# Will this change to a Trainium2 kernel pass its check?

The kernel runs 3 model parts in a row (tinystar, lstm, stablelm) on the 8 cores of one Trainium2 chip. It is written with Tile and Bass and kept as a source tree under src/, which a build step joins into one file. The check builds it, runs it in the instruction-level simulator with the race detector on, and compares the outputs with a reference. The source before the change passes.

## The change

~~~diff
--- a/src/tinystar/load.py
+++ b/src/tinystar/load.py
@@ -27,18 +27,16 @@
     for h, name in enumerate(("b_o", "b_down")):
         load(p.rows[l][0:1, h * D:(h + 1) * D], ins["tinystar_" + name][l:l + 1, :])
     s.done(lane, p.rows[l], p.other16[l])
-def first_columns(s, arena, c, p, l, bank, lane):
+def first_columns(s, arena, c, p, l, bank):
     nc = s.lanes.nc
     n = HEADS + 1
     ps = arena.bank16(bank)[:, 0:n]
-    s.pe.wait(lane, lane.n)
     k = s.pe.mark(nc.tensor.transpose(ps, p.vrows[l][:], c.ident[0:n, 0:n]))
     s.done(s.pe, p.vrows[l])
-    s.dve.wait(lane, lane.n)
     s.dve.mark(nc.vector.tensor_copy(p.vec[l][:, 0:G_M], p.vec16[l][:]))
     s.dve.wait(s.pe, k)
     s.dve.mark(nc.vector.tensor_scalar(p.vec[l][:, B_Q:B_KV], ps[:, 0:HEADS], SCALE, None, Alu.mult))
-    s.dve.mark(nc.vector.tensor_copy(p.vec[l][:, B_KV:B_KV + 1], ps[:, HEADS:n]))
+    s.give(bank, s.dve, s.dve.mark(nc.vector.tensor_copy(p.vec[l][:, B_KV:B_KV + 1], ps[:, HEADS:n])))
     s.done(s.dve, p.vec[l], p.vec16[l])
 def other_columns(s, p, l):
     s.dve.mark(s.lanes.nc.vector.tensor_copy(p.vec[l][:, G_M:B_Q], p.other16[l][:]))
@@ -49,7 +47,7 @@
     down = ins["tinystar_w_down"][l, :, :].rearrange("(b p k) n -> b p k n", p=P, k=KT)
     w_o = ins["tinystar_w_o"][l, :, :].rearrange("(u k e) n -> u e k n", u=2, e=E)
     run = RUN if l else LONG
-    loads = [p.slots.load(view("tinystar_w_q"), run), p.slots.halves(w_o[0], w_o[1], run)]
+    loads = [p.slots.load(view("tinystar_w_q")), p.slots.halves(w_o[0], w_o[1], run)]
     return loads + [p.slots.load(up[:, :, b * D:(b + 1) * D], run) for b in range(BLOCKS)] + [p.slots.load(down[b], run) for b in range(BLOCKS)]
 def loads(ins, p, l):
     return [key_value_weights(ins, p, l), *blocks(ins, p, l)]
--- a/src/tinystar/project.py
+++ b/src/tinystar/project.py
@@ -2,6 +2,7 @@
 from src.common.order import Section
 from src.common.types import P, Act, Alu
 from src.common.warm import warm
+from src.tinystar import load
 from src.tinystar.config import B_A, B_KV, B_Q, E, G_A, KT, PARTS, PER, ROWS, SCALE
 Q_BANKS = (4, 5, 1, 2, 3, 6)
 def round_off(s, p):
@@ -10,14 +11,17 @@
     s.dve.mark(s.lanes.nc.vector.tensor_tensor(low[:], p.x32[:], high[:], Alu.subtract))
     s.done(s.act, high, p.x32)
     s.done(s.dve, *p.x, p.x32)
-def normed(s, arena, c, p, l, gain, bias, x):
+def normed(s, arena, c, p, l, gain, bias, x, columns=None):
     vec = p.vec[l]
     ready = max(norm.centre(s, p.xn[:, part], x[:, part], p) for part in PARTS)
-    tiles = []
-    for h, (lane, ks) in enumerate(((s.dve, range(4)), (s.act, range(4, KT)))):
+    tiles, halves = [], ((s.dve, range(4)), (s.act, range(4, KT)))
+    ends = [norm.turn(s, c, 6 + h, arena.bank16(6 + h), [p.xn[:, k::KT] for k in ks], ready) for h, (_, ks) in enumerate(halves)]
+    if columns:
+        columns()
+        s.act.wait(s.dve, s.dve.n)
+    for h, (lane, ks) in enumerate(halves):
         ps = arena.bank16(6 + h)
-        n = norm.turn(s, c, 6 + h, ps, [p.xn[:, k::KT] for k in ks], ready)
-        lane.wait(s.pe, n)
+        lane.wait(s.pe, ends[h])
         for i, k in enumerate(ks):
             out = norm.scale(s, lane, p.ht[:, k, :], ps[:, i * P:(i + 1) * P], vec[:, gain + k:gain + k + 1], vec[:, bias + k:bias + k + 1])
             tiles.append((lane, out))
@@ -59,7 +63,8 @@
     norm.power(lanes, c, p)
     with Section(lanes, f"project{l}") as s:
         x = p.x32 if l else p.tokens
-        tiles = normed(s, arena, c, p, l, G_A, B_A, x)
+        columns = None if l else lambda: load.first_columns(s, arena, c, p, 0, 4)
+        tiles = normed(s, arena, c, p, l, G_A, B_A, x, columns)
         s.done(s.dve, p.mv, p.xn, x)
         keys_values(s, arena, p, l, tiles)
         s.done(s.pe, p.xn, c.ident)
--- a/src/tinystar/start.py
+++ b/src/tinystar/start.py
@@ -40,9 +40,7 @@
         s.done(s.pe, p.qt)
         norm.stats(s, [p.tokens[:, part] for part in PARTS], p, EPS)
         s.done(s.dve, p.tokens)
-        load.first_columns(s, arena, c, p, 0, 4, vectors)
-        s.done(s.pe, arena.pairs[2], c.ident)
-        s.done(s.dve, arena.pairs[2])
+        s.done(s.pe, c.ident)
         load.other_vectors(s, ins, p, 0, others)
         load.first_vectors(s, ins, p, 1, others)
         load.other_vectors(s, ins, p, 1, others)
@@ -55,9 +53,7 @@
     with Section(lanes, "vectors") as s:
         load.other_columns(s, p, 0)
         load.other_columns(s, p, 1)
-        load.first_columns(s, arena, c, p, 1, 5, Arrived())
+        load.first_columns(s, arena, c, p, 1, 5)
         s.done(s.pe, arena.pairs[2], c.ident)
         s.done(s.dve, arena.pairs[2])
-class Arrived:
-    n = 0
 
~~~

## Review

The change moves the first_columns work of layer 0 from the start section into normed and drops the vectors lane waits. This look asks what src/tinystar/start.py holds around the section that loaded those vectors.

~~~text
$ cat -n src/tinystar/start.py | sed -n '1,65p'
1	from src.common import moves, norm
2	from src.common.order import Section
3	from src.common.types import F32, P, Alu
4	from src.common.warm import warm
5	from src.tinystar import load
6	from src.tinystar.config import E, EPS, NEG, PARTS, ROWS
7	def gaps(nc, gap):
8	    for g in range(P // ROWS):
9	        nc.gpsimd.iota(gap[ROWS * g:ROWS * (g + 1), :], [[-128, 2], [-1, 8], [-8, 16]], base=0, channel_multiplier=8,
10	                       allow_small_or_imprecise_dtypes=True)
11	def rows_beyond(s, p):
12	    nc = s.lanes.nc
13	    s.dve.mark(nc.vector.memset(p.qt[E:P, :, :], 0.0))
14	    s.dve.mark(nc.vector.memset(p.kt[E:P, :, :], 1.0))
15	    s.dve.mark(nc.vector.memset(p.vt[:, :, E:], 1.0))
16	    s.done(s.dve, p.qt, p.kt, p.vt)
17	def masks(s, arena, c, p, gap):
18	    nc = s.lanes.nc
19	    s.dve.mark(nc.vector.tensor_scalar(gap[:], gap[:], c.core[:, 0:1], 0.0, Alu.add, Alu.is_ge))
20	    s.dve.wait_self()
21	    n = s.dve.mark(nc.vector.tensor_scalar(p.mask[:], gap[:], 1.0, -NEG, Alu.subtract, Alu.mult))
22	    s.pe.wait(s.dve, n)
23	    ps = arena.bank16(6)[:, 0:2 * P]
24	    n = moves.turn(s, c, ps, [p.mask[:, j * P:(j + 1) * P] for j in range(2)])
25	    moves.copy_after(s, s.act, p.maskt[:].rearrange("p j n -> p (j n)"), ps, (s.pe, n))
26	    s.done(s.dve, gap, p.mask, c.core)
27	    s.done(s.act, p.maskt, arena.pairs[3])
28	    s.done(s.pe, arena.pairs[3])
29	def run(lanes, arena, c, p, stream, ins, vectors, others):
30	    nc = lanes.nc
31	    gap = arena.region("act", skip=36 * 1024).take("gap", [P, 2 * P], F32)
32	    gaps(nc, gap)
33	    with Section(lanes, "start") as s:
34	        load.first_vectors(s, ins, p, 0, vectors, nc.scalar)
35	        stream.pump(s, 2)
36	        c.load_core(s)
37	        rows_beyond(s, p)
38	        s.pe.wait(s.dve, s.dve.n - 2)
39	        warm(s, arena, 0, c.ident[E:P, :], p.qt[E:P, 0, :], 8)
40	        s.done(s.pe, p.qt)
41	        norm.stats(s, [p.tokens[:, part] for part in PARTS], p, EPS)
42	        s.done(s.dve, p.tokens)
43	        load.first_columns(s, arena, c, p, 0, 4, vectors)
44	        s.done(s.pe, arena.pairs[2], c.ident)
45	        s.done(s.dve, arena.pairs[2])
46	        load.other_vectors(s, ins, p, 0, others)
47	        load.first_vectors(s, ins, p, 1, others)
48	        load.other_vectors(s, ins, p, 1, others)
49	    return gap
50	def later(lanes, arena, c, p, gap):
51	    with Section(lanes, "masks") as s:
52	        masks(s, arena, c, p, gap)
53	        s.done(s.pe, p.mask, c.ident)
54	def second_vectors(lanes, arena, c, p):
55	    with Section(lanes, "vectors") as s:
56	        load.other_columns(s, p, 0)
57	        load.other_columns(s, p, 1)
58	        load.first_columns(s, arena, c, p, 1, 5, Arrived())
59	        s.done(s.pe, arena.pairs[2], c.ident)
60	        s.done(s.dve, arena.pairs[2])
61	class Arrived:
62	    n = 0
~~~

The start section loads the first vectors of layer 0 on the scalar queue, runs first_columns on bank 4 with lane vectors, and marks pairs 2 done for PE and DVE. This look asks how src/tinystar/load.py triggers those loads and marks the rows done.

~~~text
$ cat -n src/tinystar/load.py | sed -n '1,75p'
1	import concourse.bass as bass
2	from src.common.stream import LONG, RUN, Load
3	from src.common.types import P, Alu
4	from src.tinystar.config import B_A, B_KV, B_M, B_Q, B_UP, BLOCKS, D, E, G_A, G_M, HEADS, KT, SCALE
5	def first(s, ins, c, p, lane):
6	    view = ins["tinystar_x"].rearrange("(i c) d -> i c d", c=8)[:, bass.ds(c.pid, 1), :]
7	    return s.load(lane, p.tokens[:], view.rearrange("i c d -> i (c d)"), p.tokens)
8	def key_value_weights(ins, p, l):
9	    view = lambda name: ins[name][l, :, :].rearrange("(p k) n -> p k n", k=KT)
10	    return Load(p.wkv[l], (p.wkv[l][:, :, 0:E], view("tinystar_w_k")), (p.wkv[l][:, :, E:P], view("tinystar_w_v")))
11	def first_vectors(s, ins, p, l, lane, engine=None):
12	    load = lambda out, in_: s.load(lane, out, in_, engine=engine)
13	    for at, name in ((G_A, "g_a"), (B_A, "b_a")):
14	        load(p.vec16[l][:, at:at + KT], ins["tinystar_" + name][l, :].rearrange("(p k) -> p k", k=KT))
15	    heads = ins["tinystar_b_q"][l, :].rearrange("(h e) -> h e", e=E)
16	    for h, name in enumerate(("b_k", "b_v")):
17	        cols = slice(h * E, (h + 1) * E)
18	        load(p.vrows[l][0:HEADS, cols], heads)
19	        load(p.vrows[l][HEADS:HEADS + 1, cols], ins["tinystar_" + name][l:l + 1, :])
20	    s.done(lane, p.vrows[l], p.vec16[l])
21	def other_vectors(s, ins, p, l, lane):
22	    load = lambda out, in_: s.load(lane, out, in_)
23	    for at, name in ((G_M, "g_m"), (B_M, "b_m")):
24	        load(p.other16[l][:, at - G_M:at - G_M + KT], ins["tinystar_" + name][l, :].rearrange("(p k) -> p k", k=KT))
25	    up = ins["tinystar_b_up"][l, :].rearrange("(b p k) -> p b k", p=P, k=KT)
26	    load(p.other16[l][:, B_UP - G_M:].rearrange("p (b k) -> p b k", k=KT), up)
27	    for h, name in enumerate(("b_o", "b_down")):
28	        load(p.rows[l][0:1, h * D:(h + 1) * D], ins["tinystar_" + name][l:l + 1, :])
29	    s.done(lane, p.rows[l], p.other16[l])
30	def first_columns(s, arena, c, p, l, bank, lane):
31	    nc = s.lanes.nc
32	    n = HEADS + 1
33	    ps = arena.bank16(bank)[:, 0:n]
34	    s.pe.wait(lane, lane.n)
35	    k = s.pe.mark(nc.tensor.transpose(ps, p.vrows[l][:], c.ident[0:n, 0:n]))
36	    s.done(s.pe, p.vrows[l])
37	    s.dve.wait(lane, lane.n)
38	    s.dve.mark(nc.vector.tensor_copy(p.vec[l][:, 0:G_M], p.vec16[l][:]))
39	    s.dve.wait(s.pe, k)
40	    s.dve.mark(nc.vector.tensor_scalar(p.vec[l][:, B_Q:B_KV], ps[:, 0:HEADS], SCALE, None, Alu.mult))
41	    s.dve.mark(nc.vector.tensor_copy(p.vec[l][:, B_KV:B_KV + 1], ps[:, HEADS:n]))
42	    s.done(s.dve, p.vec[l], p.vec16[l])
43	def other_columns(s, p, l):
44	    s.dve.mark(s.lanes.nc.vector.tensor_copy(p.vec[l][:, G_M:B_Q], p.other16[l][:]))
45	    s.done(s.dve, p.vec[l], p.other16[l])
46	def blocks(ins, p, l):
47	    view = lambda name: ins[name][l, :, :].rearrange("(p k) n -> p k n", k=KT)
48	    up = view("tinystar_w_up")
49	    down = ins["tinystar_w_down"][l, :, :].rearrange("(b p k) n -> b p k n", p=P, k=KT)
50	    w_o = ins["tinystar_w_o"][l, :, :].rearrange("(u k e) n -> u e k n", u=2, e=E)
51	    run = RUN if l else LONG
52	    loads = [p.slots.load(view("tinystar_w_q"), run), p.slots.halves(w_o[0], w_o[1], run)]
53	    return loads + [p.slots.load(up[:, :, b * D:(b + 1) * D], run) for b in range(BLOCKS)] + [p.slots.load(down[b], run) for b in range(BLOCKS)]
54	def loads(ins, p, l):
55	    return [key_value_weights(ins, p, l), *blocks(ins, p, l)]
~~~

This look asks what src/tinystar/project.py does in normed, keys_values and the project section on both sides of the moved work.

~~~text
$ cat -n src/tinystar/project.py | sed -n '1,80p'
1	from src.common import moves, norm
2	from src.common.order import Section
3	from src.common.types import P, Act, Alu
4	from src.common.warm import warm
5	from src.tinystar.config import B_A, B_KV, B_Q, E, G_A, KT, PARTS, PER, ROWS, SCALE
6	Q_BANKS = (4, 5, 1, 2, 3, 6)
7	def round_off(s, p):
8	    high, low = p.x
9	    s.dve.wait(s.act, moves.copy(s, s.act, high[:], p.x32[:]))
10	    s.dve.mark(s.lanes.nc.vector.tensor_tensor(low[:], p.x32[:], high[:], Alu.subtract))
11	    s.done(s.act, high, p.x32)
12	    s.done(s.dve, *p.x, p.x32)
13	def normed(s, arena, c, p, l, gain, bias, x):
14	    vec = p.vec[l]
15	    ready = max(norm.centre(s, p.xn[:, part], x[:, part], p) for part in PARTS)
16	    tiles = []
17	    for h, (lane, ks) in enumerate(((s.dve, range(4)), (s.act, range(4, KT)))):
18	        ps = arena.bank16(6 + h)
19	        n = norm.turn(s, c, 6 + h, ps, [p.xn[:, k::KT] for k in ks], ready)
20	        lane.wait(s.pe, n)
21	        for i, k in enumerate(ks):
22	            out = norm.scale(s, lane, p.ht[:, k, :], ps[:, i * P:(i + 1) * P], vec[:, gain + k:gain + k + 1], vec[:, bias + k:bias + k + 1])
23	            tiles.append((lane, out))
24	    return tiles
25	def chain(s, out, weights, p, tiles):
26	    for k in range(KT):
27	        s.pe.wait(*tiles[k])
28	        last = s.lanes.nc.tensor.matmul(out, lhsT=weights(k), rhs=p.ht[:, k, :], start=k == 0, stop=k == KT - 1)
29	    return s.pe.mark(last)
30	def keys_values(s, arena, p, l, tiles):
31	    out = arena.bank(0)[:, 0:P]
32	    n = chain(s, out, lambda k: p.wkv[l][:, k, :], p, tiles)
33	    s.dve.wait(s.pe, n)
34	    s.dve.mark(s.lanes.nc.vector.tensor_scalar(p.kv[:], out, p.vec[l][:, B_KV:B_KV + 1], None, Alu.add))
35	    s.hand(s.dve, p.kv)
36	    s.done(s.dve, arena.pairs[0])
37	    s.done(s.pe, p.wkv[l], arena.pairs[0])
38	def queries(s, arena, p, l, w, tiles):
39	    nc = s.lanes.nc
40	    for n, bank in enumerate(Q_BANKS):
41	        out = arena.bank(bank)[:, 0:P]
42	        s.claim(s.pe, bank)
43	        ready = chain(s, out, lambda k: w[:, k, n * P:(n + 1) * P], p, tiles)
44	        for half, lane in enumerate((s.act, s.dve)):
45	            h, rows = 2 * n + half, slice(half * E, (half + 1) * E)
46	            dst = p.qt[0:E, h // PER, :].rearrange("p (m h i) -> p m h i", h=PER, i=ROWS)[:, :, h % PER, :]
47	            src, bias = out[rows].rearrange("p (m i) -> p m i", i=ROWS), p.vec[l][rows, B_Q + h:B_Q + h + 1]
48	            lane.wait(s.pe, ready)
49	            if half:
50	                lane.mark(nc.vector.tensor_scalar(dst, src, SCALE, bias, Alu.mult, Alu.add))
51	            else:
52	                lane.mark(nc.scalar.activation(dst, src, Act.Identity, bias=bias, scale=SCALE))
53	            s.give(bank, lane)
54	            s.done(lane, arena.pairs[bank // 2])
55	    s.done(s.pe, p.ht, *arena.pairs)
56	    s.done(s.dve, p.qt, p.vec[l])
57	    s.done(s.act, p.qt, p.vec[l])
58	def run(lanes, arena, c, p, l):
59	    norm.power(lanes, c, p)
60	    with Section(lanes, f"project{l}") as s:
61	        x = p.x32 if l else p.tokens
62	        tiles = normed(s, arena, c, p, l, G_A, B_A, x)
63	        s.done(s.dve, p.mv, p.xn, x)
64	        keys_values(s, arena, p, l, tiles)
65	        s.done(s.pe, p.xn, c.ident)
66	        w = p.slots.take()
67	        queries(s, arena, p, l, w, tiles)
68	        if l:
69	            round_off(s, p)
70	        s.claim(s.pe, 5)
71	        warm(s, arena, 5, c.ident[:], w[:, 0, 0:512], 10)
72	        p.slots.free(s, w)
73	        c.table(s, Act.Exp)
74	        s.done(s.dve, p.ht, p.rstd)
75	        s.done(s.act, p.ht)
~~~

load.py lines 34 and 37 hold the two lane waits that the change drops. This look asks what wait, done, give, hand and claim do in src/common/order.py, since the dropped vectors wait, the deleted pairs 2 marks and the new give on bank 4 all hinge on them.

~~~text
$ cat -n src/common/order.py | sed -n '1,80p'
1	class Lane:
2	    def __init__(self, engine, sem):
3	        self.engine, self.sem, self.n, self.seen = engine, sem, 0, {}
4	    def mark(self, inst, by=1):
5	        inst.then_inc(self.sem, by)
6	        self.n += by
7	        return self.n
8	    def wait(self, other, n):
9	        if n > self.seen.get(other, 0):
10	            self.engine.wait_ge(other.sem, n)
11	            self.seen[other] = n
12	    def wait_self(self):
13	        self.wait(self, self.n)
14	class Lanes:
15	    def __init__(self, tc, dmas):
16	        nc = tc.nc
17	        self.tc, self.nc = tc, nc
18	        self.spare = [tc.alloc_semaphore(f"dma{i}") for i in range(dmas)]
19	        self.pe = Lane(nc.tensor, tc.alloc_semaphore("lane_pe"))
20	        self.act = Lane(nc.scalar, tc.alloc_semaphore("lane_act"))
21	        self.dve = Lane(nc.vector, tc.alloc_semaphore("lane_dve"))
22	        self.pool = Lane(nc.gpsimd, tc.alloc_semaphore("lane_pool"))
23	        self.sp = Lane(nc.sync, None)
24	        self.dmas = []
25	    def dma(self):
26	        lane = Lane(None, self.spare.pop(0))
27	        self.dmas.append(lane)
28	        return lane
29	class Section:
30	    def __init__(self, lanes, name):
31	        self.lanes, self.name, self.keys, self.credits, self.arrivals = lanes, name, {}, {}, {}
32	        self.ends, self.hands, self.banks = {}, [], {}
33	        self.pe, self.act, self.dve, self.pool, self.sp = lanes.pe, lanes.act, lanes.dve, lanes.pool, lanes.sp
34	    def _all(self):
35	        return [self.pe, self.act, self.dve, self.pool, self.sp, *self.lanes.dmas]
36	    def __enter__(self):
37	        for lane in self._all():
38	            lane.n, lane.seen = 0, {}
39	        self.guard = self.lanes.tc.tile_critical(name=self.name, done=self.keys)
40	        self.guard.__enter__()
41	        return self
42	    def done(self, lane, *tensors):
43	        self.banks.update({(lane, t.name): (lane.n, t) for t in tensors if t.name.startswith("banks")})
44	        self.ends.setdefault(lane, {}).update((t.name, t) for t in tensors if not t.name.startswith("banks"))
45	    def hand(self, lane, *tensors, skip=0):
46	        self.hands.append((lane, lane.n + skip, tensors))
47	    def alone(self, c, lane, *tensors):
48	        self.hand(lane, *tensors)
49	        lane.mark(lane.engine.copy(c.spark[:], c.minus_half[:]) if lane is self.act else lane.engine.engine_nop())
50	    def early(self, lane, *tensors):
51	        lane.engine.clobber_nop([lane.engine.lower_ap(t[:]) for t in tensors])
52	    def give(self, what, lane, n=None):
53	        self.credits.setdefault(what, []).append((lane, lane.n if n is None else n))
54	    def claim(self, lane, *what):
55	        for one in what:
56	            for other, n in self.credits.pop(one, ()):
57	                lane.wait(other, n)
58	    def arrived(self, lane, tensor):
59	        for dma, n in self.arrivals.get(tensor.name, ()):
60	            lane.wait(dma, n)
61	    def load(self, lane, out, in_, *tensors, engine=None, run=None):
62	        cap = {"max_dma_last_dim": run} if run else {}
63	        n = lane.mark((engine or self.lanes.nc.sync).dma_start(out=out, in_=in_, **cap), 16)
64	        if tensors:
65	            self.done(lane, *tensors)
66	        return n
67	    def __exit__(self, *args):
68	        if args[0] is None:
69	            for (lane, _), (n, bank) in self.banks.items():
70	                self.keys.setdefault((lane.sem, n), []).append(bank[:])
71	            for lane, n, tensors in self.hands:
72	                self.keys.setdefault((lane.sem, min(n, lane.n)), []).extend(t[:] for t in tensors)
73	            for lane in self._all():
74	                if lane.n:
75	                    self.keys.setdefault((lane.sem, lane.n), []).extend(t[:] for t in self.ends.get(lane, {}).values())
76	        return self.guard.__exit__(*args)
~~~

Lines 8 to 11 of src/common/order.py make wait a semaphore threshold skipped once seen, and lines 52 to 57 make claim wait on given credits; lines 67 to 75 hand done counts to tile_critical. This look asks what src/common/norm.py waits for in centre, turn and scale, where vec now becomes a same-section operand.

~~~text
$ cat -n src/common/norm.py | sed -n '1,60p'
1	from contextlib import nullcontext
2	from src.common import moves
3	from src.common.types import Act, Alu
4	def stats(s, chunks, p, eps):
5	    for i, x in enumerate(chunks):
6	        s.dve.mark(s.lanes.nc.vector.bn_stats(p.st[:, i, :], x))
7	    finish_stats(s, p, eps)
8	def finish_stats(s, p, eps):
9	    nc = s.lanes.nc
10	    s.dve.wait_self()
11	    s.dve.mark(nc.vector.bn_aggr(p.mv[:], p.st[:]))
12	    s.dve.wait_self()
13	    s.dve.mark(nc.vector.tensor_scalar(p.rstd[:], p.mv[:, 1:2], eps, None, Alu.add))
14	    s.hand(s.dve, p.rstd, p.st, p.mv)
15	def power(lanes, c, p, send=None):
16	    with lanes.tc.issue_after(send.ins) if send is not None else nullcontext():
17	        lanes.nc.gpsimd.tensor_tensor(p.rstd[:], p.rstd[:], c.minus_half[:], Alu.pow)
18	def centre(s, out, x, p):
19	    return s.dve.mark(s.lanes.nc.vector.tensor_scalar(out, x, p.mv[:, 0:1], p.rstd[:, 0:1], Alu.subtract, Alu.mult))
20	def turn(s, c, bank, ps, tiles, ready):
21	    s.claim(s.pe, bank)
22	    s.pe.wait(s.dve, ready)
23	    return moves.turn(s, c, ps, tiles)
24	def scale(s, lane, out, ps, gain, bias):
25	    nc = s.lanes.nc
26	    if lane is s.dve:
27	        return lane.mark(nc.vector.tensor_scalar(out, ps, gain, bias, Alu.mult, Alu.add))
28	    return lane.mark(nc.scalar.activation(out, ps, Act.Identity, bias=bias, scale=gain))
~~~

Lines 10 and 12 of src/common/norm.py wait on the DVE lane itself between a DVE write and a DVE read, while line 27 reads gain with no such wait. Hazards so far: the DVE read of vec after its own write, the vrows and vec16 load now awaited elsewhere, and bank 4 between two PE users. In the change, DVE writes vec from vec16, and scale then reads gain from vec on DVE; wait(pe, ends[0]) is skipped since k was seen. This look asks where src uses wait_self or waits on its own lane.

~~~text
$ grep -rnE 'wait_self|dve\.wait\(s\.dve|act\.wait\(s\.act|pe\.wait\(s\.pe|pool\.wait\(s\.pool' src
src/tinystar/start.py:20:    s.dve.wait_self()
src/tinystar/attend.py:103:        s.dve.wait_self()
src/common/norm.py:10:    s.dve.wait_self()
src/common/norm.py:12:    s.dve.wait_self()
src/common/order.py:12:    def wait_self(self):
src/common/consts.py:21:            s.pool.wait(s.pool, n)
src/lstm/cell.py:45:    s.dve.wait_self()
src/lstm/cell.py:53:    s.dve.wait_self()
src/lstm/cell.py:58:    s.dve.wait_self()
src/stablelm/attend.py:54:        s.dve.wait_self()
src/stablelm/attend.py:68:        s.dve.wait_self()
src/stablelm/attend.py:70:        s.dve.wait_self()
src/stablelm/attend.py:73:        s.dve.wait_self()
src/stablelm/attend.py:75:        s.dve.wait_self()
src/stablelm/attend.py:113:        s.dve.wait_self()
src/stablelm/attend.py:130:        s.dve.wait_self()
src/stablelm/attend.py:132:        s.dve.wait_self()
src/stablelm/load.py:23:    s.dve.wait_self()
src/stablelm/heads.py:51:    s.dve.wait_self()
src/stablelm/heads.py:56:    s.dve.wait_self()
src/stablelm/heads.py:58:    s.dve.wait_self()
src/stablelm/heads.py:61:    s.dve.wait_self()
src/stablelm/keys.py:12:            s.dve.wait_self()
~~~

The grep listed the wait_self lines in src. This look asks what the docs state for tile_critical sections: which waits Tile puts on the first access and which it leaves to the author.

~~~text
$ grep -rnE tile_critical docs/trainium-docs/programming-models
(library or docs, not printed)
~~~

The grep pointed to docs/trainium-docs/programming-models/02-tile.md line 118, which calls a section raw Bass and says that Tile puts no waits between the body's own instructions, those of a single engine included, and lines 128 and 140 on the entry waits and done. This look asks who waits for earlier loads at entry.

~~~text
$ cat -n docs/trainium-docs/programming-models/02-tile.md | sed -n '114,172p'
(library or docs, not printed)
~~~

Lines 118, 153 and 169 of 02-tile.md show that in a section with done= Tile makes a body instruction wait for earlier work on its tensors, so the instructions that use vrows and vec16 wait for the loads, while order inside the body stays with the kernel. The DVE read of vec stays open. This look asks where stablelm/heads.py guards DVE reads of recent DVE writes.

~~~text
$ cat -n src/stablelm/heads.py | sed -n '12,66p'
12	    s.hand(s.dve, p.x)
13	def turned(s, arena, c, p):
14	    ready = [norm.centre(s, p.xn[:, h * 512:(h + 1) * 512], x, p) for h, x in enumerate(halves(p))]
15	    s.done(s.dve, p.mv, p.rstd, p.xn, p.x)
16	    for h, lane in enumerate((s.dve, s.act)):
17	        n = norm.turn(s, c, 6 + h, arena.bank16(6 + h), [p.xn[:, k * P:(k + 1) * P] for k in TURNED[h]], max(ready))
18	        lane.wait(s.pe, n)
19	        scaled(s, lane, arena, p, h)
20	    s.done(s.pe, p.xn, c.ident, arena.pairs[3])
21	def scaled(s, lane, arena, p, h):
22	    ps = arena.bank16(6 + h)
23	    for k in twice(h):
24	        i = k % 8 - TURNED[h][0]
25	        norm.scale(s, lane, p.ht[:, k, :], ps[:, i * P:(i + 1) * P], p.vec[:, k:k + 1], p.vec[:, KT + k:KT + k + 1])
26	    s.give(6 + h, lane)
27	    s.give(("ht", h), lane)
28	    s.done(lane, p.ht, p.vec, arena.pairs[3])
29	def project(s, arena, c, p, n):
30	    nc = s.lanes.nc
31	    bank, cols = 6 + n % 2, slice(n * OWN, (n + 1) * OWN)
32	    s.claim(s.pe, bank)
33	    ps = arena.bank(bank)[:, 0:OWN]
34	    for h in range(2):
35	        s.claim(s.pe, ("ht", h))
36	        for k in twice(h):
37	            nc.tensor.matmul(ps, lhsT=p.ht[:, k, :], rhs=p.w[n][:, k, :], start=k == 0, stop=False)
38	    k = s.pe.mark(nc.tensor.matmul(ps, lhsT=c.ones[:, 0:P], rhs=p.bias[:, cols], start=False, stop=True))
39	    s.give(p.w[n].name, s.pe, k)
40	    lane = s.dve if n % 2 else s.act
41	    s.give(bank, lane, moves.copy_after(s, lane, p.qkv[:, cols], ps, (s.pe, k)))
42	    s.give("qkv", lane)
43	    s.hand(s.pe, p.ht)
44	    s.done(s.pe, p.w[n], p.bias, c.ones, arena.pairs[3])
45	    s.done(lane, p.qkv, arena.pairs[3])
46	def rotate(s, p):
47	    nc = s.lanes.nc
48	    x = p.qkv[:, 0:2 * OWN].rearrange("p (h t r) -> p h t r", h=2 * HEADS, r=ROT)[:, :, 0:2, :]
49	    a, b = (p.rot[:, i, :].rearrange("p (h t r) -> p h t r", t=2, r=ROT) for i in range(2))
50	    s.claim(s.dve, "qkv")
51	    s.dve.wait_self()
52	    s.dve.mark(nc.vector.tensor_tensor(a, x, p.cs[:, 0:2, :].unsqueeze(1).to_broadcast([P, 2 * HEADS, 2, ROT]), Alu.mult))
53	    for t in range(2):
54	        one = p.cs[:, 2 + t:3 + t, :].to_broadcast([P, 2 * HEADS, ROT])
55	        s.dve.mark(nc.vector.tensor_tensor(b[:, :, t, :], x[:, :, 1 - t, :], one, Alu.mult))
56	    s.dve.wait_self()
57	    n = s.dve.mark(nc.vector.tensor_tensor(x, a, b, Alu.add))
58	    s.dve.wait_self()
59	    q, k = p.qkv[:, 0:OWN], p.qkv[:, OWN:2 * OWN]
60	    s.dve.mark(nc.vector.tensor_tensor(k, q, k, Alu.mult))
61	    s.dve.wait_self()
62	    s.dve.mark(nc.vector.tensor_reduce(p.stat[:, 7, :], k.rearrange("p (h e) -> p h e", e=E), axis=Axis.X, op=Alu.add))
63	    moves.copy_after(s, s.act, p.qd[:], q, (s.dve, n))
64	    s.done(s.dve, p.qkv, p.rot, p.cs, p.stat)
65	    s.done(s.act, p.qkv, p.qd)
66	def regroup(s, p, ps, values, out, picks, rows=slice(0, P)):
~~~

Lines 51, 56, 58 and 61 of stablelm/heads.py put wait_self before DVE reads of recent DVE writes, at line 56 several instructions back. The skip of wait(pe, ends[0]) depends on the mark order, so this look asks what src/common/moves.py turn returns and whether it makes DVE wait.

~~~text
$ cat -n src/common/moves.py | sed -n '1,30p'
1	from src.common.types import P
2	def turn(s, c, out, tiles, rows=slice(0, P)):
3	    n, at = rows.stop - rows.start, 0
4	    for t in tiles:
5	        cols = t.shape[-1]
6	        last = s.lanes.nc.tensor.transpose(out[0:cols, at:at + n], t, c.ident[rows, rows])
7	        at += n
8	    return s.pe.mark(last)
9	def copy(s, lane, out, in_):
10	    nc = s.lanes.nc
11	    return lane.mark((nc.scalar.copy if lane is s.act else nc.vector.tensor_copy)(out, in_))
12	def copy_after(s, lane, out, in_, *counts):
13	    for other, n in counts:
14	        lane.wait(other, n)
15	    return copy(s, lane, out, in_)
~~~

As project.py line 62 calls normed, its vec reads start at columns G_A and B_A, and the first DVE copy writes the slice 0:G_M. This look asks for the values of G_A, B_A, G_M, B_Q and B_KV in the configuration, to see whether these bytes overlap.

~~~text
$ grep -rnE 'G_A|B_A|G_M|B_Q|B_KV|KT\b|VECTORS' src/tinystar/config.py
3:KT = D // 128
5:BLOCKS = UT // KT
13:G_A, B_A, G_M, B_M, B_UP, B_Q, B_KV = 0, 6, 12, 18, 24, 36, 48
14:VECTORS = 49
~~~

The configuration gives G_A 0, B_A 6 and G_M 12, so the first DVE copy writes columns 0 to 11, among them all that the DVE scale instructions read (0 to 3 and 6 to 9). moves.py line 8 returns a PE mark and adds no DVE wait; each later PE mark is larger, so the skip of the ends wait holds. The open part is whether the detector reports this unwaited DVE pair, which this check is to show.

## Verdict

1. The change moves first_columns of layer 0 from the start section (start.py 43) into normed, between both turns and the scale instructions.
2. vrows and vec16 loads: load.py 34 and 37 waited for them. Tile now orders them, since load.py 20 lists both under the load semaphore; the Tile page says that in a section with done= a body instruction waits for earlier work on its tensors. Closed.
3. Bank 4: give after the last DVE read; queries claims it (project.py 42, order.py 54 to 57). Banks 6 and 7: both turns precede the scales, and chain waits for each tile (project.py 27). Closed.
4. ACT reads of vec: the new act.wait on DVE covers them. PE's transpose waits for no new DVE or ACT mark, so no cycle shows.
5. DVE reads of vec: before, write and read lay in two sections, and Tile ordered them. Now tensor_copy writes columns 0 to 11 and norm.py 27 reads columns 0 to 3 and 6 to 9 as pointer scalars on DVE. The wait for ends[0] is skipped (order.py 9), as k is larger; even if issued it proves nothing about that copy. No wait_self stands there, while start.py 20 and norm.py 10 and 12 have one. Tile adds none between the instructions of one section. The detector likely reports this read after write: data race.

Forecast: data race.

## The check

~~~text
tile_stack_tinystar_lstm_stablelm.py: 35 modules, 1711 lines
E   concourse.bass_interp.WorkerRaceCondition: Worker process crashed during simulation: 1 (exit code 1), 2 (exit code 1), 3 (exit code 1), 4 (exit code 1), 5 (exit code 1), 6 (exit code 1), 7 (exit code 1), 8 (exit code 1)
E   Worker 1 raised bass_rust.RaceCondition: Single-core race (core 0)
E   READ(timed_kernel/ts_vec0_135) without proper synchronization with prior op WRITE(timed_kernel/ts_vec0_135) which is DVE instruction #17, but this READ is only synchronized with DVE instructions through #16.
E   Prior Instruction I-382 : DVE TensorCopy wait:S[dma12]>=96 out=[dt.float32@timed_kernel/ts_vec0_135_set:[[49, 128], [1, 12]]] in=[dt.bfloat16@timed_kernel/ts_vec160_131_set:[[12, 128], [1, 12]]]  update:S[lane_dve]++1 layer=timed_kernel
E   Current Instruction I-387 : DVE TensorScalarPtr out=[dt.bfloat16@timed_kernel/ts_ht_101_set:[[768, 128], [1, 128]]] in=[dt.bfloat16@banks67_set:[[2048, 128], [1, 128]], dt.float32@timed_kernel/ts_vec0_135_set:[[49, 128], [1, 1]], dt.float32@timed_kernel/ts_vec0_135_set+6:[[49, 128], [1, 1]]] op0=AluOpType.mult reverse0=False op1=AluOpType.add reverse1=False apply_transpose=False is_tensor_scalar_addr=False is_scalar_tensor_tensor=False is_tensor_tensor_scan=False negate_second_output=False  update:S[lane_dve]++1 layer=timed_kernel
E   Prior WRITE AP: PhysicalAccessPattern(ap=[[49, 128], [1, 12]], offset=0, dtype=dt.float32, dynamic_ap_info=None, memref='timed_kernel/ts_vec0_135', memsetref='timed_kernel/ts_vec0_135_set', shape_register=None, bass_ap=None)
E   Current READ AP: PhysicalAccessPattern(ap=[[49, 128], [1, 1]], offset=0, dtype=dt.float32, dynamic_ap_info=None, memref='timed_kernel/ts_vec0_135', memsetref='timed_kernel/ts_vec0_135_set', shape_register=None, bass_ap=None)
E   Shadow view of prior WRITE:63
E   Shadow view of current READ:87
E   Prior Instruction Traceback:
E     File "test_sim_stack_tinystar_lstm_stablelm.py", line 1161, in test_tile_stack_tinystar_lstm_stablelm
E       _rtest()
E     File "test_sim_stack_tinystar_lstm_stablelm.py", line 867, in test_tile_stack_tinystar_lstm_stablelm
E       _ret = tile_stack_tinystar_lstm_stablelm_kernel(tc, ins, outs)
E     File "src/main.py:10, in tile_stack_tinystar_lstm_stablelm_kernel
E       schedule__run(tc, ins, outs)
E     File "src/schedule.py:51, in schedule__run
E       tinystar_layers__run(lanes, arena, c, ts, stream, exchange, ins, vectors, ls.y0, hand_over, keys)
E     File "src/tinystar/layers.py:6, in tinystar_layers__run
E       tinystar_project__run(lanes, arena, c, p, l)
E     File "src/tinystar/project.py:67, in tinystar_project__run
E       tiles = tinystar_project__normed(s, arena, c, p, l, tinystar_config__G_A, tinystar_config__B_A, x, columns)
E     File "src/tinystar/project.py:20, in tinystar_project__normed
E       columns()
E     File "src/tinystar/project.py:66, in <lambda>
E       columns = None if l else lambda: tinystar_load__first_columns(s, arena, c, p, 0, 4)
E     File "src/tinystar/load.py:36, in tinystar_load__first_columns
E       s.dve.mark(nc.vector.tensor_copy(p.vec[l][:, 0:tinystar_config__G_M], p.vec16[l][:]))
E   Current Instruction Traceback:
E     File "test_sim_stack_tinystar_lstm_stablelm.py", line 1161, in test_tile_stack_tinystar_lstm_stablelm
E       _rtest()
E     File "test_sim_stack_tinystar_lstm_stablelm.py", line 867, in test_tile_stack_tinystar_lstm_stablelm
E       _ret = tile_stack_tinystar_lstm_stablelm_kernel(tc, ins, outs)
E     File "src/main.py:10, in tile_stack_tinystar_lstm_stablelm_kernel
E       schedule__run(tc, ins, outs)
E     File "src/schedule.py:51, in schedule__run
E       tinystar_layers__run(lanes, arena, c, ts, stream, exchange, ins, vectors, ls.y0, hand_over, keys)
E     File "src/tinystar/layers.py:6, in tinystar_layers__run
E       tinystar_project__run(lanes, arena, c, p, l)
E     File "src/tinystar/project.py:67, in tinystar_project__run
...
E     File "src/common/norm.py:27, in common_norm__scale
E       return lane.mark(nc.vector.tensor_scalar(out, ps, gain, bias, common_types__Alu.mult, common_types__Alu.add))
E   caused by RuntimeError: in instruction I-387: OpDebugInfo(OpDebugInfoData { op_name: None, tensorizer_id: None, filename: Some("tile_stack_tinystar_lstm_stablelm.py"), lineno: Some(307), bass_funcname: Some("common_norm__scale"), kernel_name: Some("test_tile_stack_tinystar_lstm_stablelm:timed_kernel"), 
E   (The other workers' errors are in this exception's `raised`, and on stderr.)
1 failed
~~~

## Finding the cause

The check answered that the detector does report the pair: I-387, norm.py 27, reads ts_vec0 and is only ordered with DVE through instruction 16, while the load.py 36 copy is instruction 17. This look asks how the changed normed stands line by line, to place one wait of DVE on itself.

~~~text
$ cat -n src/tinystar/project.py | sed -n '10,45p'
10	    s.dve.wait(s.act, moves.copy(s, s.act, high[:], p.x32[:]))
11	    s.dve.mark(s.lanes.nc.vector.tensor_tensor(low[:], p.x32[:], high[:], Alu.subtract))
12	    s.done(s.act, high, p.x32)
13	    s.done(s.dve, *p.x, p.x32)
14	def normed(s, arena, c, p, l, gain, bias, x, columns=None):
15	    vec = p.vec[l]
16	    ready = max(norm.centre(s, p.xn[:, part], x[:, part], p) for part in PARTS)
17	    tiles, halves = [], ((s.dve, range(4)), (s.act, range(4, KT)))
18	    ends = [norm.turn(s, c, 6 + h, arena.bank16(6 + h), [p.xn[:, k::KT] for k in ks], ready) for h, (_, ks) in enumerate(halves)]
19	    if columns:
20	        columns()
21	        s.act.wait(s.dve, s.dve.n)
22	    for h, (lane, ks) in enumerate(halves):
23	        ps = arena.bank16(6 + h)
24	        lane.wait(s.pe, ends[h])
25	        for i, k in enumerate(ks):
26	            out = norm.scale(s, lane, p.ht[:, k, :], ps[:, i * P:(i + 1) * P], vec[:, gain + k:gain + k + 1], vec[:, bias + k:bias + k + 1])
27	            tiles.append((lane, out))
28	    return tiles
29	def chain(s, out, weights, p, tiles):
30	    for k in range(KT):
31	        s.pe.wait(*tiles[k])
32	        last = s.lanes.nc.tensor.matmul(out, lhsT=weights(k), rhs=p.ht[:, k, :], start=k == 0, stop=k == KT - 1)
33	    return s.pe.mark(last)
34	def keys_values(s, arena, p, l, tiles):
35	    out = arena.bank(0)[:, 0:P]
36	    n = chain(s, out, lambda k: p.wkv[l][:, k, :], p, tiles)
37	    s.dve.wait(s.pe, n)
38	    s.dve.mark(s.lanes.nc.vector.tensor_scalar(p.kv[:], out, p.vec[l][:, B_KV:B_KV + 1], None, Alu.add))
39	    s.hand(s.dve, p.kv)
40	    s.done(s.dve, arena.pairs[0])
41	    s.done(s.pe, p.wkv[l], arena.pairs[0])
42	def queries(s, arena, p, l, w, tiles):
43	    nc = s.lanes.nc
44	    for n, bank in enumerate(Q_BANKS):
45	        out = arena.bank(bank)[:, 0:P]
~~~

The lines show that line 21 makes ACT, but not DVE, wait for the DVE marks of first_columns, and that for DVE the wait of line 24 names a PE count below the one already waited for in first_columns. The patch puts a wait of DVE on its own lane behind line 21. The run is to show whether that is the whole cure.

The detector names I-387, the tensor_scalar of norm.py 27 on DVE, reading columns 0 and 6 of ts_vec0, against I-382, the tensor_copy of load.py 36, DVE instruction 17, which writes columns 0 to 11; the read is ordered with DVE only through 16. The change moved first_columns of layer 0 into normed (project.py 20), in the section that reads the columns. Line 21 makes ACT wait for the DVE count, but DVE waits for no DVE count: its line 24 wait for ends[0], a PE count, is skipped, since first_columns already waited for a larger one, and Tile adds no wait between the instructions of one section. Before, write and read were in two sections, and Tile ordered them.

~~~diff
--- a/src/tinystar/project.py
+++ b/src/tinystar/project.py
@@ -19,6 +19,7 @@
     if columns:
         columns()
         s.act.wait(s.dve, s.dve.n)
+        s.dve.wait_self()
     for h, (lane, ks) in enumerate(halves):
         ps = arena.bank16(6 + h)
         lane.wait(s.pe, ends[h])
~~~

The kernel likely passes. DVE waits for its own count after all three column writes, so the gain and bias reads of layer 0, and the later B_Q and B_KV reads on DVE, follow them. The other hazards that were traced were closed by waits already present.

~~~text
tile_stack_tinystar_lstm_stablelm.py: 35 modules, 1712 lines
Relative error of output 0 in the simulator: 4.566e-03
Relative error of output 1 in the simulator: 4.888e-03
Relative error of output 2 in the simulator: 5.971e-03
1 passed
~~~

## Why

The change moved the call of first_columns for layer 0 out of the start section into normed in src/tinystar/project.py, whose section also reads the tile ts_vec0. The tensor_copy of load.py line 36, DVE instruction 17, writes columns 0 to 11; the tensor_scalar of norm.py line 27, also on DVE, then reads columns 0 and 6 as gain and bias. ACT got a wait on lane_dve, DVE itself none, and RaceCondition reported the read as ordered only through DVE instruction 16. Adding s.dve.wait_self() behind the ACT wait was the sole edit, and the check passed.

In these runs, a layer 0 gain and bias read of ts_vec0 on DVE failed behind a DVE write in the same section with no DVE wait on lane_dve between them, and held with that wait or with write and read in separate sections.

Read before the verdict: src/tinystar/start.py:1-65, src/tinystar/load.py:1-75, src/tinystar/project.py:1-80, src/common/order.py:1-80, src/common/norm.py:1-60, docs/trainium-docs/programming-models/02-tile.md:114-172, src/stablelm/heads.py:12-66, src/common/moves.py:1-30.
